# Will this change to a Trainium2 kernel pass its check?

The kernel runs 3 model parts in a row (nomic, lumina, bloom560) on the 8 cores of one Trainium2 chip. It is written with Tile and Bass and kept as a source tree under src/, which a build step joins into one file. The check builds it, runs it in the instruction-level simulator with the race detector on, and compares the outputs with a reference. The source before the change passes.

## The change

~~~diff
--- a/src/bloom/cache.py
+++ b/src/bloom/cache.py
@@ -30,9 +30,12 @@
     rows = "(k p) c -> p k c"
     for i, name in enumerate("qkv"):
         load("b_wqkv", t["b_wqkv"][:, :, 128 * i:128 * (i + 1)], ins[f"bloom560_w_{name}"].rearrange(rows, p=128), after)
-    load("b_wo", t["b_wo"][:, :, :], ins["bloom560_w_o"].rearrange(rows, p=128), after)
     load("b_wu", t["b_wu"][:, :, :], ins["bloom560_w_up"].rearrange(rows, p=128), after)
     load("b_wd", t["b_wd"][:, :, :], ins["bloom560_w_down"].rearrange(rows, p=128), after)
+def out_projection(core, after):
+    view = core.ins["bloom560_w_o"].rearrange("(k p) c -> p k c", p=128)
+    for k in (0, 4):
+        core.stream.load("b_wo", core.t["b_wo"][:, k:k + 4, :], view[:, k:k + 4, :], after)
 def vectors(core):
     ins, p = core.ins, core.params
     for name in ("g_a", "b_a", "g_m", "b_m", "b_q", "b_k", "b_v", "b_o", "b_up"):
--- a/src/bloom/config.py
+++ b/src/bloom/config.py
@@ -8,7 +8,7 @@
     "bloom560_w_q": (None, ABH), "bloom560_w_k": (None, ABH), "bloom560_w_v": (None, ABH),
     "bloom560_b_q": (ABH,), "bloom560_b_k": (ABH,), "bloom560_b_v": (ABH,),
     "bloom560_k_past": (None, ABH, None, None), "bloom560_v_past": (None, ABH, None, None),
-    "bloom560_w_o": (None, ABH), "bloom560_b_o": (ABH,), "bloom560_slope": (ABH,),
+    "bloom560_slope": (ABH,),
     "bloom560_w_up": (None, ABH), "bloom560_b_up": (ABH,), "bloom560_w_down": (ABH, None),
 }
 
--- a/src/bloom/flow.py
+++ b/src/bloom/flow.py
@@ -1,4 +1,5 @@
 from src.bloom import attention as b_att
+from src.bloom import cache as b_cache
 from src.bloom import out as b_out
 from src.bloom import qkv as b_qkv
 def pause(n):
@@ -10,15 +11,15 @@
     yield from b_qkv.project(core)
     b_att.bias(core)
     yield from b_att.scores(core)
+    b_cache.out_projection(core, [core.pe.mark()])
     yield from pause(4)
     yield from b_att.mix(core)
     came = b_att.share(core, exchange)
-    yield from pause(10)
-    came = b_out.project(core, exchange, came)
-    yield from pause(13)
-    yield from b_out.ffn(core, came)
+    yield from pause(14)
+    yield from b_out.project(core, came)
+    yield from b_out.ffn(core)
     yield
     came = b_out.parts(core, exchange)
-    yield from pause(12)
+    yield from pause(14)
     core.y2 = b_out.total(core, came)
 
--- a/src/bloom/out.py
+++ b/src/bloom/out.py
@@ -2,22 +2,27 @@
 from src.common.mm import accumulate
 from src.bloom.config import B, D, FT, KD
 from src.bloom.norm import norm
-def project(core, exchange, came):
+def project(core, came):
     t, v, pe = core.t, core.nc.vector, core.nc.tensor
     bank = core.side.next()
-    ps = bank.take(pe)[:, 0:B]
+    ps = bank.take(pe)[:, 0:KD * B].rearrange("p (m b) -> p m b", b=B)
     core.stream.need(pe, "b_wo")
     came.wait(pe)
-    done = core.pe.by(accumulate(core, ps, [(t["b_wo"][:, k, :], t["b_mixes"][:, k, :]) for k in range(KD)]))
+    for m in range(KD):
+        inst = accumulate(core, ps[:, m, :], [(t["b_wo"][:, k, 128 * m:128 * (m + 1)], t["b_mixes"][:, k, :]) for k in range(KD)])
+        if m % 2 and m < KD - 1:
+            yield
+    done = core.pe.by(inst)
+    yield
     done.wait(v)
-    mark = core.dve.by(v.tensor_scalar_add(t["b_y"][:, :], ps, core.params.col("b_b_o")))
+    bias = core.params.col("b_b_o", 0, KD).unsqueeze(2).to_broadcast([128, KD, B])
+    mark = core.dve.by(v.tensor_add(t["b_y"][:, :, :], ps, bias))
     bank.give(mark)
-    return exchange.post("b_y", lambda r: [(to, t["b_ys"][:, r, :], t["b_y"][:, :]) for to in range(8)], [mark])
-def ffn(core, came):
+    mark.wait(v)
+    core.dve.by(v.tensor_add(t["b_x"][:, :, :], t["b_x"][:, :, :], t["b_y"][:, :, :])).wait(v)
+def ffn(core):
     t, v, pe = core.t, core.nc.vector, core.nc.tensor
-    came.wait(v)
     x = t["b_x"]
-    core.dve.by(v.tensor_add(x[:, :, :], x[:, :, :], t["b_ys"][:, :, :])).wait(v)
     yield from norm(core, x, "b_g_m", "b_b_m")
     bank = core.side.next()
     ps = bank.take(pe)[:, 0:FT * B].rearrange("p (m b) -> p m b", b=B)
--- a/src/bloom/plan.py
+++ b/src/bloom/plan.py
@@ -15,14 +15,13 @@
     a.take("b_P", [128, PAST + 4], BF16)
     Region(core, F1, WO, (L_FFN, END)).take("b_wd", [128, FT, D], BF16)
     c = Region(core, F2 + 6144 + 3072 + 6528, P, (L_FFN, END))
-    c.take("b_wo", [128, KD, 128], BF16)
+    Region(core, KEYS, F1, (B_FFN, END)).take("b_wo", [128, KD, D], BF16)
     c.take("b_parts", [128, D], BF16)
     s = core.t["spare"]
     s.life = (L_FFN, END)
     r = core.t["small"]
     r.life = (N_PREP, END)
     r.take("b_mixes", [128, KD, B], BF16)
-    r.take("b_ys", [128, KD, B], F32)
     s.take("b_xT", [128, KD, B], BF16)
     s.take("b_x", [128, KD, B], F32)
     s.take("b_c", [128, KD, B], F32)
@@ -39,7 +38,7 @@
     s.take("b_PT", [128, 4, 128], BF16)
     s.take("b_mix", [128, B], BF16)
     s.take("b_mid", [128, 2, B], F32)
-    s.take("b_y", [128, B], F32)
+    s.take("b_y", [128, KD, B], F32)
     s.take("b_pre", [128, FT, B], F32)
     s.take("b_hid", [128, FT, B], BF16)
     s.take("b_bias", [1, D], BF16)
--- a/src/lumina/ffn.py
+++ b/src/lumina/ffn.py
@@ -9,8 +9,8 @@
         self.core, self.view, self.slot = core, {}, {}
         self.kept = Ring(Slot(t[f"l_kept{i}"]) for i in range(2))
         self.ring = Ring(Slot(t[f"l_unit{i}"]) for i in range(10))
-        head = [("g", 0), ("u", 0), ("g", 1), ("u", 1), ("d", 0), ("d", 1)]
-        self.order = head + [(n, j) for j in range(2, FT // 2) for n in "gu"] + [("d", j) for j in range(2, FT // 2)]
+        head = [("g", 2), ("u", 2), ("g", 0), ("u", 0), ("g", 1), ("d", 0), ("d", 1), ("u", 1)]
+        self.order = head + [(n, j) for j in range(3, FT // 2) for n in "gu"] + [("d", j) for j in range(2, FT // 2)]
     def load(self, count, after=()):
         first = ((self.core.pid >> 1) & 3) * 2
         for name, j in self.order[:count]:
--- a/src/lumina/flow.py
+++ b/src/lumina/flow.py
@@ -41,21 +41,23 @@
     x2 = l_out.project(core, arrived)
     marks = l_out.normalize(core, x2)
     came, next_came = l_out.share(core, exchange, marks)
-    ready = l_out.join(core, came, next_came)
+    blocks, next_ready = l_out.join(core, came, next_came)
     b_att.prepare(core)
     core.stream.hold(came)
     core.l_units.load(3, core.now())
     b_att.loads(core)
     b_cache.weights(core, [*core.now(), y_came.left])
     l_ffn.start(core)
-    core.warm(core.banks.slot[7], 8)
-    for m in (ready, *marks):
+    core.warm(core.banks.slot[7], 6)
+    for m in (blocks, *marks):
         m.wait(pe)
+    l_ffn.hidden(core, core.l_units, (4, 5))
+    next_ready.wait(pe)
     l_ffn.hidden(core, core.l_units, range(EARLY))
     parts_came = l_ffn.early(core, exchange, core.dve.mark())
     steps = bloom.layer(core, exchange, parts_came, next_came)
     between = lambda: next(steps, None)
-    hid = l_ffn.hidden(core, core.l_units, range(EARLY, FT), between)
+    hid = l_ffn.hidden(core, core.l_units, range(6, FT), between)
     for q in range(len(PIECES)):
         bank, came = l_ffn.down(core, exchange, core.l_units, q, hid, between)
         l_fin.piece(core, exchange, q, bank, came)
--- a/src/lumina/out_proj.py
+++ b/src/lumina/out_proj.py
@@ -78,9 +78,9 @@
     return came, next_came
 def join(core, came, next_came):
     t, v = core.t, core.nc.vector
-    mark = core.dve.by(v.tensor_copy(t["l_H"][:, :, 0:BLOCK], t["l_h2T_own"][:, :, :]))
+    core.dve.by(v.tensor_copy(t["l_H"][:, :, 0:BLOCK], t["l_h2T_own"][:, :, :]))
     came.wait(v)
-    core.dve.by(v.tensor_copy(t["l_H"][:, :, BLOCK:2 * BLOCK], t["l_h2T"][:, :, :]))
+    blocks = core.dve.by(v.tensor_copy(t["l_H"][:, :, BLOCK:2 * BLOCK], t["l_h2T"][:, :, :]))
     next_came[0].wait(v)
-    return core.dve.by(v.tensor_copy(t["l_H"][:, :, 2 * BLOCK:], t["l_h2b"][:, :, :]))
+    return blocks, core.dve.by(v.tensor_copy(t["l_H"][:, :, 2 * BLOCK:], t["l_h2b"][:, :, :]))
 
--- a/src/nomic/flow.py
+++ b/src/nomic/flow.py
@@ -36,23 +36,25 @@
     core.warm(core.banks.slot[4], 8)
     core.ident_ready.wait(pe)
     turn = core.banks.ring(6, 7)
-    prep.turn_x(core, turn, range(5))
+    prep.turn_x(core, turn)
+    came = prep.share_x(core, exchange, [core.dve.mark(), core.act.mark()])
     ready = prep.tables(core)
-    prep.turn_x(core, turn, range(5, 10))
     bulk(core, core.pe.mark())
     prep.turn_tables(core, turn, ready)
     core.cast()
     core.mark_all(pe, v)
     rope = Rope(core, core.t["n_rope_at"], UNIT, "halves", core.banks.ring(0, 1), core.banks.ring(2, 3))
     core.stream.need(pe, "w_kA", "w_qA", "w_B")
-    jobs = [n_qkv.keys_a(core, c) for c in range(4)] + [n_qkv.queries_a(core, c) for c in range(2)] + [n_qkv.single_b(core, c) for c in range(4)]
-    vring = core.banks.ring(4, 5)
-    for i, job in enumerate(jobs):
-        rope.run(job)
-        if i > 1:
-            n_qkv.value(core, vring, i - 2)
+    kinds = {"k": n_qkv.keys_a, "q": n_qkv.queries_a, "s": n_qkv.single_b}
+    vring, tiles = core.banks.ring(4, 5), iter(range(10))
+    for i, (kind, chunk) in enumerate(("k0", "k1", "q0", "q1", "s0", "s1", "k2", "k3", "s2", "s3")):
+        if i == 6:
+            came.wait(pe)
+        rope.run(kinds[kind](core, int(chunk)))
+        if i not in (0, 6):
+            n_qkv.value(core, vring, next(tiles))
     rope.flush()
-    for kt in (8, 9):
+    for kt in tiles:
         n_qkv.value(core, vring, kt)
     core.dve.mark().wait(pe)
     padded.wait(pe)
--- a/src/nomic/inputs.py
+++ b/src/nomic/inputs.py
@@ -2,16 +2,12 @@
 from src.common.heads import columns
 from src.nomic.config import D, MAIN, REST
 def early(core):
-    t, load, pid = core.t, core.stream.load, core.pid
-    sides = (pid & 1, (pid + 1) & 1)
-    for side, h in enumerate(sides):
-        mains = _side(core.ins["nomic_x"][256:, :], h, 4).rearrange("i p c -> p i c")
-        for i in (0, 2):
-            load(f"x{5 * side + i}", t["n_x_nat"][:, 5 * side + i:5 * side + i + 2, 0:D], mains[:, i:i + 2, :])
-        load(f"x{5 * side + 4}", t["n_x_nat"][:, 5 * side + 4, 0:D], _side(core.ins["nomic_x"][0:256, :], h, 1)[0])
-        if side == 0:
-            _projections(core, pid, ("w_kA", "w_qA"))
-    _projections(core, pid, ("w_B", "w_v"))
+    t, load, h = core.t, core.stream.load, core.pid & 1
+    mains = _side(core.ins["nomic_x"][256:, :], h, 4).rearrange("i p c -> p i c")
+    for i in (0, 2):
+        load(f"x{i}", t["n_x_nat"][:, i:i + 2, 0:D], mains[:, i:i + 2, :])
+    load("x4", t["n_x_nat"][:, 4, 0:D], _side(core.ins["nomic_x"][0:256, :], h, 1)[0])
+    _projections(core, core.pid, ("w_kA", "w_qA", "w_B", "w_v"))
 def _side(rows, h, tiles):
     return rows.rearrange("(two i p) c -> two i p c", two=2, i=tiles)[bass.ds(h, 1)].squeeze(0)
 def tables(core):
--- a/src/nomic/plan.py
+++ b/src/nomic/plan.py
@@ -30,7 +30,7 @@
     a.take("n_rs_main", [128, D], BF16, (N_FFN, N_FIN))
     a.take("n_rs_rest", [REST, D], BF16, (N_FFN, N_FIN))
     e = Region(core, F1, F2 + 1024, (N_PREP, N_QKV))
-    e.take("n_xT", [128, KD, T], BF16)
+    e.take("n_xT", [128, 2, KD, OWN], BF16)
     e.take("n_tabT", [128, 2, T], BF16)
     core.t["n_rope_at"] = Region(core, e.at, e.at + 4608, (N_QKV, N_QKV))
     e.take("n_x_nat", [128, 10, D + 256], BF16, (N_PREP, N_PREP))
--- a/src/nomic/prep.py
+++ b/src/nomic/prep.py
@@ -2,12 +2,10 @@
 from src.common.core import BF16
 from src.common.mm import transposes
 from src.nomic.config import BLOCK, D, KD, MAIN, REST
-def _places(tensor, tile):
-    side, i = divmod(tile, 5)
-    at = 4 * BLOCK * side
-    if i < 4:
-        return tensor[:, :, at + BLOCK * i:at + BLOCK * i + MAIN]
-    return tensor[:, :, at:at + 4 * BLOCK].rearrange("p k (i j) -> p k i j", j=BLOCK)[:, :, :, MAIN:]
+def _places(side, tile):
+    if tile < 4:
+        return side[:, :, BLOCK * tile:BLOCK * tile + MAIN]
+    return side.rearrange("p k (i j) -> p k i j", j=BLOCK)[:, :, :, MAIN:]
 def _moved(core, on_dve, out, in_, done):
     if on_dve:
         done.wait(core.nc.vector)
@@ -20,17 +18,19 @@
         out = x[:, :, D + 128 * n:D + 128 * (n + 1)].rearrange("p t (r c) -> p t r c", c=32)
         core.dve.by(v.tensor_copy(out, cs[:, n, :, :].unsqueeze(2).to_broadcast([128, 10, 4, 32])))
     return core.dve.mark()
-def turn_x(core, ring, tiles):
+def turn_x(core, ring):
     t, pe = core.t, core.nc.tensor
-    for tile in tiles:
-        core.stream.need(pe, f"x{tile - tile % 5 % 2 if tile % 5 < 4 else tile}")
+    for tile in range(5):
+        core.stream.need(pe, f"x{tile - tile % 2}")
         bank = ring.next()
         ps = half_words(bank.take(pe))[:, 0:D].rearrange("p (k c) -> p k c", c=128)
         done = core.pe.by(transposes(core, [(ps[:, k, :], t["n_x_nat"][:, tile, 128 * k:128 * (k + 1)]) for k in range(KD)]))
-        out = _places(t["n_xT"], tile)
-        src = ps if tile % 5 < 4 else ps.rearrange("p k (i j) -> p k i j", j=REST)
-        bank.give(_moved(core, tile % 2 == 0, out, src, done))
+        src = ps if tile < 4 else ps.rearrange("p k (i j) -> p k i j", j=REST)
+        bank.give(_moved(core, tile % 2 == 0, _places(t["n_xT"][:, 0, :, :], tile), src, done))
         core.warm(core.banks.slot[4], 2)
+def share_x(core, exchange, marks):
+    xT = core.t["n_xT"]
+    return exchange.post("n_xT", lambda r: [(r ^ 1, xT[:, 1, :, :], xT[:, 0, :, :])], marks)
 def turn_tables(core, ring, ready):
     t, pe = core.t, core.nc.tensor
     ready.wait(pe)
--- a/src/nomic/qkv.py
+++ b/src/nomic/qkv.py
@@ -5,7 +5,8 @@
 def _job(core, cols, chunk, stack, dests):
     t = core.t
     span = slice(UNIT * chunk, UNIT * (chunk + 1))
-    pairs = [(t["n_wqkv"][:, k, cols], t["n_xT"][:, k, span]) for k in range(KD)]
+    at = UNIT * (chunk % 2)
+    pairs = [(t["n_wqkv"][:, k, cols], t["n_xT"][:, chunk // 2, k, at:at + UNIT]) for k in range(KD)]
     tab = t["n_tabT"]
     stack = stack and t[stack][:, span]
     return Job(pairs, tab[:, 0, span], tab[:, 1, span], stack, [(r, 64, d[0:64, h, span]) for r, d, h in dests])
@@ -21,6 +22,7 @@
     core.stream.need(pe, "w_v")
     bank = ring.next()
     ps = bank.take(pe)[:, 0:64 * HEADS]
-    done = core.pe.by(accumulate(core, ps, [(t["n_xT"][:, k, 128 * kt:128 * (kt + 1)], t["n_wqkv"][:, k, 384:576]) for k in range(KD)]))
+    side, at = kt // 5, 128 * (kt % 5)
+    done = core.pe.by(accumulate(core, ps, [(t["n_xT"][:, side, k, at:at + 128], t["n_wqkv"][:, k, 384:576]) for k in range(KD)]))
     bank.give(core.on_act(t["n_V"][:, kt, :, 0:64], ps.rearrange("p (h e) -> p h e", e=64), "Copy", (done,)))
 
~~~

## Review

The diff reshapes n_xT in src/nomic/plan.py to two sides, the second filled by a peer core through share_x. Where does n_xT lie, what lifetimes does its region have, and which tiles use the same bytes before and after?

~~~text
$ cat -n src/nomic/plan.py | sed -n '1,60p'
1	from src.common.arena import Region
2	from src.common.core import BF16, F32
3	from src.common.layout import A, F1, F2, P, W, WO
4	from src.common.norms import Moments
5	from src.common.stages import L_OUT, N_ATT, N_FFN, N_FIN, N_OUT, N_PREP, N_QKV
6	from src.nomic.config import BLOCK, D, FT, HEADS, KD, OWN, REST, T, UNIT
7	def place(core):
8	    w = Region(core, W, A, (N_PREP, N_FFN))
9	    w.take("n_wqkv", [128, KD, 3 * 64 * HEADS], BF16, (N_PREP, N_QKV))
10	    w.take("n_wo", [128, KD, D], BF16, (N_PREP, N_OUT))
11	    w.take("n_wg", [128, KD, FT * 128], BF16)
12	    s = Region(core, w.at, A, (N_QKV, N_ATT))
13	    s.take("n_KA", [128, T], BF16)
14	    s.take("n_QA", [128, OWN], BF16)
15	    core.t["n_att_at"] = s
16	    u = Region(core, WO, F2, (N_ATT, N_FFN))
17	    u.take("n_wu", [128, KD, FT * 128], BF16)
18	    u.take("n_wd", [128, FT, D], BF16)
19	    a = Region(core, A, F1, (N_PREP, N_FIN))
20	    a.take("n_rows", [128, 4, D], BF16)
21	    a.take("n_x_main", [128, D], BF16, (N_PREP, N_OUT))
22	    a.take("n_x_rest", [REST, D], BF16, (N_PREP, N_OUT))
23	    core.t["n_mo"] = [Moments(a, f"n_mo{i}", 2) for i in range(2)]
24	    a.take("n_mixT", [128, KD, BLOCK], BF16, (N_ATT, N_OUT))
25	    a.take("n_mixA", [128, OWN], BF16, (N_ATT, N_OUT))
26	    a.take("n_mixB", [64, OWN], BF16, (N_ATT, N_OUT))
27	    a.take("n_x1_main", [128, D], BF16, (N_OUT, N_FIN))
28	    a.take("n_x1_rest", [REST, D], BF16, (N_OUT, N_FIN))
29	    a.take("n_x1T", [128, 2, KD, BLOCK], BF16, (N_OUT, N_FFN))
30	    a.take("n_rs_main", [128, D], BF16, (N_FFN, N_FIN))
31	    a.take("n_rs_rest", [REST, D], BF16, (N_FFN, N_FIN))
32	    e = Region(core, F1, F2 + 1024, (N_PREP, N_QKV))
33	    e.take("n_xT", [128, KD, T], BF16)
34	    e.take("n_tabT", [128, 2, T], BF16)
35	    core.t["n_rope_at"] = Region(core, e.at, e.at + 4608, (N_QKV, N_QKV))
36	    e.take("n_x_nat", [128, 10, D + 256], BF16, (N_PREP, N_PREP))
37	    e.at += 1024 + 2560
38	    e.take("n_cs", [128, 2, 10, 32], BF16, (N_PREP, N_PREP))
39	    k = Region(core, F2 + 1024, P, (N_PREP, N_ATT))
40	    k.take("n_KT", [128, HEADS, T], BF16)
41	    k.take("n_QT", [128, HEADS, OWN], BF16)
42	    k.take("n_V", [128, T // 128, HEADS, 128], BF16)
43	    core.t["n_sums_at"] = Region(core, k.at, P, (N_QKV, N_ATT))
44	    f = Region(core, F1, WO, (N_FIN, L_OUT))
45	    f.take("n_y_main", [128, D], BF16)
46	    f.take("n_y_rest", [REST, D], BF16)
47	    f.life = (N_OUT, N_OUT)
48	    f.take("n_xhat_main", [128, D], BF16)
49	    f.take("n_xhat_rest", [REST, D], BF16)
50	    h = Region(core, F2, P, (N_FFN, N_FFN))
51	    h.take("n_silu", [128, 2, UNIT], BF16)
52	    m = Region(core, h.at, P, (N_FIN, N_FIN))
53	    m.take("n_mid_main", [128, D], F32)
54	    m.take("n_mid_rest", [REST, D], F32)
55	    h.take("n_hidT", [128, FT, UNIT], BF16)
56	    h.take("n_part_main", [128, D], BF16, (N_FFN, N_FIN))
57	    h.take("n_part_rest", [2 * REST, D], BF16, (N_FFN, N_FIN))
~~~

Lines 32-38 answer the question for n_xT: it starts region e at F1, lives N_PREP to N_QKV, and keeps its KD by T footprint if T is twice OWN; regions f (line 44) and u (line 16) overlap F1 to F2 later. Which instructions run around the new share_x and the wait on came in src/nomic/flow.py, and what follows that reuses e?

~~~text
$ cat -n src/nomic/flow.py | sed -n '1,80p'
1	from src.bloom import cache as b_cache
2	from src.common import consts
3	from src.common.params import Params
4	from src.common.rope import Rope
5	from src.lumina import attention as l_att
6	from src.lumina import ffn as l_ffn
7	from src.lumina import fold as l_fold
8	from src.lumina import handover as l_hand
9	from src.lumina import inputs as l_in
10	from src.lumina import mod as l_mod
11	from src.lumina import prep as l_prep
12	from src.nomic import attention as n_att
13	from src.nomic import ffn as n_ffn
14	from src.nomic import finish as n_fin
15	from src.nomic import inputs as n_in
16	from src.nomic import out_proj as n_out
17	from src.nomic import prep, qkv as n_qkv
18	from src.nomic.config import MAIN, REST, UNIT
19	def begin(core, region):
20	    consts.load(core, region, (1e-05, 1e-06), lambda: n_in.tables(core))
21	    core.params = Params(core, region)
22	    n_in.early(core)
23	def bulk(core, after):
24	    core.stream.hold(after)
25	    for name in ("g_a", "b_a", "g_m", "b_m"):
26	        core.params.vector(f"n_{name}", core.ins[f"nomic_{name}"])
27	    l_in.vectors(core)
28	    b_cache.vectors(core)
29	    n_in.late(core)
30	    l_in.tables(core)
31	    l_in.projections(core)
32	def layer(core, exchange):
33	    pe, v, act = core.nc.tensor, core.nc.vector, core.nc.scalar
34	    core.zeros_ready = core.dve.by(v.memset(core.t["zeros"][:, :], 0.0))
35	    padded = n_att.surround(core)
36	    core.warm(core.banks.slot[4], 8)
37	    core.ident_ready.wait(pe)
38	    turn = core.banks.ring(6, 7)
39	    prep.turn_x(core, turn, range(5))
40	    ready = prep.tables(core)
41	    prep.turn_x(core, turn, range(5, 10))
42	    bulk(core, core.pe.mark())
43	    prep.turn_tables(core, turn, ready)
44	    core.cast()
45	    core.mark_all(pe, v)
46	    rope = Rope(core, core.t["n_rope_at"], UNIT, "halves", core.banks.ring(0, 1), core.banks.ring(2, 3))
47	    core.stream.need(pe, "w_kA", "w_qA", "w_B")
48	    jobs = [n_qkv.keys_a(core, c) for c in range(4)] + [n_qkv.queries_a(core, c) for c in range(2)] + [n_qkv.single_b(core, c) for c in range(4)]
49	    vring = core.banks.ring(4, 5)
50	    for i, job in enumerate(jobs):
51	        rope.run(job)
52	        if i > 1:
53	            n_qkv.value(core, vring, i - 2)
54	    rope.flush()
55	    for kt in (8, 9):
56	        n_qkv.value(core, vring, kt)
57	    core.dve.mark().wait(pe)
58	    padded.wait(pe)
59	    core.pin_table()
60	    n_in.ffn(core, core.now())
61	    l_in.modulation(core)
62	    att = n_att.bound(core)
63	    att.begin((0, 1), [lambda: l_prep.spread(core)])
64	    att.open()
65	    core.act.mark().wait(pe)
66	    att.run()
67	    core.banks.unwide(att.wide)
68	    arrived = n_att.send(core, exchange, att.scaled)
69	    core.warm(core.banks.slot[7], 6)
70	    core.params.turn(core.banks.slot[4])
71	    core.params.ready.wait(act)
72	    scond = l_mod.condition(core)
73	    core.pin_table()
74	    l_prep.turn(core, core.banks.ring(5, 6), core.dve.mark())
75	    tiles = n_out.project(core, arrived)
76	    l_mod.matvec(core, range(5), scond)
77	    marks = n_out.normalize(core, tiles)
78	    came = n_out.send(core, exchange, marks)
79	    mod_came = l_mod.share(core, exchange, l_mod.matvec(core, range(5, 9), scond))
80	    x1 = n_out.natural(core)
~~~

Line 52 of the changed file adds a wait on came only for the PE, while the post reads n_xT side 0 by DMA; the flow lines do not show who guards that source. Where are post, left and the layout marks F1, WO, F2, KEYS, with the sizes that place n_xT and b_wo?

~~~text
$ grep -rnE 'def post|\.left|class (Exchange|Came|Stream|Region|Core|Params)|KEYS|^(F1|F2|WO|W|A|P|[A-Z0-9, ]+) = |def (hold|need|load|vector|now|mark_all|natural|col)\b' src
src/bloom/config.py:1:B, D, FF, E, PAST = 16, 1024, 4096, 64, 512
src/bloom/config.py:2:KD = D // 128
src/bloom/config.py:3:FT = FF // 8 // 128
src/bloom/config.py:4:EPS = 1e-05
src/bloom/config.py:5:SCALE = 0.125
src/bloom/config.py:6:ABH = ("core_a", "core_b", "hbm")
src/bloom/config.py:7:SHARDS = {
src/bloom/plan.py:3:from src.common.layout import F1, F2, KEYS, P, P_WORK, S, WO
src/bloom/plan.py:7:    Region(core, KEYS, F1, (L_QKV, B_ATT)).take("b_KT", [128, B, PAST], BF16)
src/bloom/attention.py:6:TOP, SUM, INV, NEW, SLOPE = range(5)
src/common/params.py:4:class Params:
src/common/params.py:11:    def vector(self, name, vec):
src/common/params.py:30:    def col(self, name, k=0, n=1):
src/common/arena.py:4:BASE, TOP = LOW, 229368
src/common/arena.py:18:class Region:
src/common/core.py:6:F32, BF16 = mybir.dt.float32, mybir.dt.bfloat16
src/common/core.py:7:class Core:
src/common/core.py:25:    def now(self):
src/common/core.py:27:    def mark_all(self, *engs):
src/common/banks.py:3:F32, BF16 = mybir.dt.float32, mybir.dt.bfloat16
src/common/banks.py:4:BANK = 512
src/common/stream.py:2:class Stream:
src/common/stream.py:6:    def load(self, name, out, in_, after=()):
src/common/stream.py:15:    def hold(self, *marks):
src/common/stream.py:18:    def need(self, eng, *names):
src/common/consts.py:6:E = 64
src/common/consts.py:7:STAGING = WO + 33664
src/common/consts.py:32:def load(core, region, epsilons, tables):
src/common/layout.py:1:LOW, W, A, F1, WO, F2, P, S, END = 16512, 26624, 70400, 101248, 109568, 146432, 169728, 226304, 229368
src/common/layout.py:7:KEYS = F1 - 16384
src/common/attention.py:7:SCALE = 0.125
src/common/attention.py:8:MAXROWS = slice(64, 66)
src/common/attention.py:9:LAG, RESUME = 2, 5
src/common/exchange.py:4:ROWS = 4
src/common/exchange.py:16:        self.count, self.left, self.after, self.near_only = count, left, after, near_only
src/common/exchange.py:25:        self.mark.left = Mark(left, left.n)
src/common/exchange.py:51:            pool.remote_dma_fused(batch, local_sem=self.left.sem)
src/common/exchange.py:53:            pool.sem_inc(self.left.sem, max(self.own))
src/common/exchange.py:65:class Exchange:
src/common/exchange.py:68:    def post(self, name, moves, after=(), near_only=False):
(87 lines in all)
~~~

The grep gave layout marks and showed post in src/common/exchange.py line 68 and left at lines 16 to 53, but no release of the source of n_xT. How does post stage descriptors, count arrivals and order the sends, and what does wait or left guard?

~~~text
$ cat -n src/common/exchange.py | sed -n '1,80p'
1	from concourse import bass
2	from src.common.sems import Mark
3	from src.common.topology import RANKS, address, die, engine_masks, rank_of
4	ROWS = 4
5	def _ones(masks):
6	    return sum(bin(m).count("1") for m in masks)
7	def _start(ap):
8	    return ap.start_partition() if str(ap.space).endswith("SB") or "SBUF" in str(ap.space) else 0
9	def _pieces(dst, src, engine, engines):
10	    at = (_start(dst) or _start(src)) // ROWS
11	    runs = sorted(range(engine, src.shape[0] // ROWS, engines), key=lambda j: ((at + j) >> 4, (at + j) & 7))
12	    first = len(runs) * engine // 16 % len(runs)
13	    return [([src[ROWS * j:ROWS * (j + 1)]], dst[ROWS * j:ROWS * (j + 1)]) for j in runs[first:] + runs[:first]]
14	class Post:
15	    def __init__(self, count, left, moves, after, near_only):
16	        self.count, self.left, self.after, self.near_only = count, left, after, near_only
17	        self.moves = [moves(r) for r in range(RANKS)]
18	        self._spread(16)
19	        if not self._even():
20	            self._spread(min(_ones([m]) for masks in self.masks for m in masks))
21	            assert self._even(), (self.came, self.own)
22	        count.n += max(self.came)
23	        left.n += max(self.own)
24	        self.mark = Mark(count, count.n)
25	        self.mark.left = Mark(left, left.n)
26	    def _spread(self, most):
27	        self.masks = [engine_masks(r, [(m[0], m[2].shape[0] // ROWS) for m in self.moves[r]], most, self.near_only) for r in range(RANKS)]
28	        self.own = [_ones(masks) for masks in self.masks]
29	        self.came = [0] * RANKS
30	        for moves, masks in zip(self.moves, self.masks):
31	            for (to, _, _), mask in zip(moves, masks):
32	                self.came[to] += _ones([mask])
33	    def _even(self):
34	        return len(set(self.came) - {0}) == 1 and len(set(self.own) - {0}) == 1
35	    def emit(self, pool, arm):
36	        r = rank_of(arm)
37	        for m in self.after:
38	            pool.wait_ge(m.count.sem, m.n)
39	        batch = []
40	        for (to, dst, src), mask in sorted(zip(self.moves[r], self.masks[r]), key=lambda m: die(m[0][0]) == die(r)):
41	            pa = address(arm, to)
42	            to_core = dict(rid=pa.rid, pnc=pa.pnc, write_sem=self.count.sem)
43	            if len(self.moves[r]) > 1:
44	                batch.append(bass.RemoteDMATransfer(dma_engine_mask=mask, srcs=[src], dsts=[bass.Dst(dst, **to_core)]))
45	                continue
46	            engines = [e for e in range(16) if mask >> e & 1]
47	            for i, e in enumerate(engines):
48	                pieces = [(s, [bass.Dst(d, **to_core)]) for s, d in _pieces(dst, src, i, len(engines))]
49	                batch.append(bass.RemoteDMATransfer(dma_engine_mask=1 << e, pieces=pieces))
50	        if batch:
51	            pool.remote_dma_fused(batch, local_sem=self.left.sem)
52	        else:
53	            pool.sem_inc(self.left.sem, max(self.own))
54	        if not self.came[r]:
55	            pool.sem_inc(self.count.sem, max(self.came))
56	class Chore:
57	    def __init__(self, count, build, after):
58	        self.count, self.build, self.after = count, build, after
59	        count.n += 1
60	        self.mark = Mark(count, count.n)
61	    def emit(self, pool, arm):
62	        for m in self.after:
63	            pool.wait_ge(m.count.sem, m.n)
64	        self.build(pool).then_inc(self.count.sem, 1)
65	class Exchange:
66	    def __init__(self, core):
67	        self.core, self.items = core, []
68	    def post(self, name, moves, after=(), near_only=False):
69	        p = Post(self.core.count(name), self.core.count(name + "_left"), moves, list(after), near_only)
70	        self.items.append(p)
71	        return p.mark
72	    def chore(self, build, after=()):
73	        c = Chore(self.core.pool, build, list(after))
74	        self.items.append(c)
75	        return c.mark
76	    def emit(self):
77	        pool = self.core.nc.gpsimd
78	        counts = {id(p.left): p.left for p in self.items if isinstance(p, Post)}
79	        for arm in pool.switch_core_id(n=256):
80	            for item in self.items:
~~~

In src/nomic/flow.py, bulk (lines 23-31) calls core.stream.hold on the mark passed to it, and line 60 hands core.now() to n_in.ffn. Which engines does core.now cover, and what does core.mark_all order?

~~~text
$ cat -n src/common/core.py | sed -n '1,70p'
1	from concourse import mybir
2	from src.common.arena import Arena
3	from src.common.banks import Banks
4	from src.common.sems import Count
5	from src.common.stream import Stream
6	F32, BF16 = mybir.dt.float32, mybir.dt.bfloat16
7	class Core:
8	    def __init__(self, tc, ins):
9	        nc = self.nc = tc.nc
10	        self.tc, self.ins = tc, {name: tensor[:] for name, tensor in ins.items()}
11	        self.pe, self.act, self.dve = Count(tc, "pe"), Count(tc, "act"), Count(tc, "dve")
12	        self.arena = Arena(nc)
13	        self.banks = Banks(nc)
14	        self.pool = Count(tc, "pool")
15	        landed = {}
16	        self.stream, self.front = Stream(tc, nc.sync, "stream", 12, landed), Stream(tc, nc.scalar, "front", 12, landed)
17	        self.t, self.dram, self.counts, self.alu = {}, {}, {}, mybir.AluOpType
18	    def place(self, name, shape, dtype, offset, life):
19	        self.t[name] = self.arena.place(name, shape, dtype, offset, life)
20	        return self.t[name]
21	    def count(self, name):
22	        if name not in self.counts:
23	            self.counts[name] = Count(self.tc, name)
24	        return self.counts[name]
25	    def now(self):
26	        return [c.mark() for c in (self.pe, self.act, self.dve)]
27	    def mark_all(self, *engs):
28	        for m in self.now():
29	            for eng in engs:
30	                m.wait(eng)
31	    def warm(self, bank, n, columns=512):
32	        ps = bank.take(self.nc.tensor)
33	        self.zeros_ready.wait(self.nc.tensor)
34	        for _ in range(n):
35	            self.nc.tensor.matmul(ps[:, 0:columns], lhsT=self.t["zeros"][:, 0:128], rhs=self.t["zeros"][:, 0:columns], start=True, stop=True)
36	    def pin_table(self):
37	        self.nc.scalar.preload_act_table_set("natural_log_exp_and_others")
38	    def on_pool(self, inst):
39	        return self.pool.by(inst)
40	    def on_act(self, out, in_, func="Copy", after=(), **kw):
41	        for m in after:
42	            m.wait(self.nc.scalar)
43	        return self.act.by(self.nc.scalar.activation(out, in_, getattr(mybir.ActivationFunctionType, func), **kw))
~~~

src/common/exchange.py lines 25 and 51 show left as the outbound source guard, and lines 76-80 emit posts in order on gpsimd; core.now covers PE, ACT and DVE. Which gpsimd work or chore stands ahead of the n_xT post, and which posts and waits on left exist in src/?

~~~text
$ grep -rnE 'on_pool|gpsimd|\.chore\(|\.left\b|\.post\(|\.emit\(|rank_of|n_y_main|n_y_rest|b_KT|b_ys|F1, WO|l_unit|l_H\b|b_bias' src
src/bloom/plan.py:7:    Region(core, KEYS, F1, (L_QKV, B_ATT)).take("b_KT", [128, B, PAST], BF16)
src/bloom/plan.py:16:    Region(core, F1, WO, (L_FFN, END)).take("b_wd", [128, FT, D], BF16)
src/bloom/plan.py:25:    r.take("b_ys", [128, KD, B], F32)
src/bloom/plan.py:45:    s.take("b_bias", [1, D], BF16)
src/bloom/attention.py:45:            accumulate(core, ps[32 * c:32 * (c + 1), :], [(t["b_Q"][:, 4 * c + i, :], t["b_KT"][:, 4 * c + i, :])], start=i == 0, stop=i == 3)
src/bloom/attention.py:98:    return exchange.post("b_mix", lambda r: [(to, t["b_mixes"][:, r, :], t["b_mix"][:, :]) for to in range(8)], [core.mix_ready])
src/bloom/cache.py:19:    out = t["b_KT"][:, 2 * two:2 * two + 2, :].rearrange("p b c -> p (b c)")
src/bloom/cache.py:29:    load("b_bias", t["b_bias"][:, :], ins["bloom560_b_down"].unsqueeze(0), after)
src/bloom/out.py:15:    return exchange.post("b_y", lambda r: [(to, t["b_ys"][:, r, :], t["b_y"][:, :]) for to in range(8)], [mark])
src/bloom/out.py:20:    core.dve.by(v.tensor_add(x[:, :, :], x[:, :, :], t["b_ys"][:, :, :])).wait(v)
src/bloom/out.py:41:    return exchange.post("b_parts", lambda r: [(to, t["b_parts"][B * r:B * (r + 1), :], t["b_part"][:, :]) for to in range(8)], [mark])
src/bloom/out.py:44:    core.stream.need(pe, "b_bias")
src/bloom/out.py:55:        core.pe.by(accumulate(core, ps, [(t["b_ones"][:, :], t["b_bias"][:, cols])], start=False)).wait(v)
src/schedule.py:41:        exchange.emit()
src/common/core.py:38:    def on_pool(self, inst):
src/common/layout.py:1:LOW, W, A, F1, WO, F2, P, S, END = 16512, 26624, 70400, 101248, 109568, 146432, 169728, 226304, 229368
src/common/exchange.py:3:from src.common.topology import RANKS, address, die, engine_masks, rank_of
src/common/exchange.py:16:        self.count, self.left, self.after, self.near_only = count, left, after, near_only
src/common/exchange.py:25:        self.mark.left = Mark(left, left.n)
src/common/exchange.py:36:        r = rank_of(arm)
src/common/exchange.py:51:            pool.remote_dma_fused(batch, local_sem=self.left.sem)
src/common/exchange.py:53:            pool.sem_inc(self.left.sem, max(self.own))
src/common/exchange.py:77:        pool = self.core.nc.gpsimd
src/common/exchange.py:78:        counts = {id(p.left): p.left for p in self.items if isinstance(p, Post)}
src/common/exchange.py:81:                item.emit(pool, arm)
src/common/topology.py:16:def rank_of(arm):
src/common/topology.py:19:    logical = arm.logical - rank_of(arm) + rank
src/nomic/flow.py:94:    lefts = [main_came.left, rest_came.left, *(m.left for m in arrived)]
src/nomic/flow.py:97:    core.l_units = l_ffn.Units(core)
src/nomic/flow.py:102:    core.l_units.load(7, [fed, *lefts])
src/nomic/flow.py:104:    core.l_units.load(2, [*core.kt_ready, *lefts])
src/nomic/plan.py:44:    f = Region(core, F1, WO, (N_FIN, L_OUT))
src/nomic/plan.py:45:    f.take("n_y_main", [128, D], BF16)
src/nomic/plan.py:46:    f.take("n_y_rest", [REST, D], BF16)
src/nomic/finish.py:23:        return [(0, y0[256 + MAIN * b:256 + MAIN * (b + 1), :], t["n_y_main"][:, :]),
src/nomic/finish.py:24:                (0, y0[REST * b:REST * (b + 1), :], t["n_y_rest"][0:REST, :])]
src/nomic/finish.py:25:    return exchange.post("n_y0", moves, marks)
src/nomic/attention.py:5:    t, pool = core.t, core.nc.gpsimd
src/nomic/attention.py:8:        mark = core.on_pool(pool.memset(view, value))
src/nomic/attention.py:32:    return [exchange.post("n_mix_b", moves("B", range(4)), [scaled[1]]), exchange.post("n_mix_a0", moves("A", range(2)), [scaled[3]]),
(75 lines in all)
~~~

The listing shows n_att.surround memsets on the pool ahead and, at line 94 of src/nomic/flow.py, left marks gathered from main_came, rest_came and arrived; it was cut at 40 lines. Lines 44-49 of src/nomic/plan.py put n_xhat and n_y over n_xT side 0. Which engine writes n_xhat in out_proj.py, and after which waits?

~~~text
$ cat -n src/nomic/out_proj.py | sed -n '1,70p'
1	from src.common.banks import half_words
2	from src.common.mm import accumulate, transposes
3	from src.common.norms import rstd, stats
4	from src.nomic.config import BLOCK, D, EPS, KD, MAIN, REST
5	HALF = D // 2
6	ROWS = ((REST, MAIN, "rest"), (MAIN, 0, "main"))
7	def project(core, arrived):
8	    t, pe, c = core.t, core.nc.tensor, core.c
9	    core.stream.need(pe, "n_wo", "n_x_own")
10	    tiles = []
11	    for n, (rows, at, name) in enumerate(ROWS):
12	        for j in range(2):
13	            tiles.append((rows, at, slice(HALF * j, HALF * (j + 1)), name, core.banks.slot[2 * n + j].take(pe)[0:rows, 0:HALF]))
14	    def add(ks, **kw):
15	        for rows, at, cols, _, ps in tiles:
16	            accumulate(core, ps, [(t["n_mixT"][:, k, at:at + rows], t["n_wo"][:, k, cols]) for k in ks], start=False, **kw)
17	            yield core.pe.by(core.last_matmul)
18	    for rows, at, cols, name, ps in tiles:
19	        accumulate(core, ps, [(c["ident"][0:rows, 0:rows], t[f"n_x_{name}"][0:rows, cols])], stop=False)
20	    arrived[0].wait(pe)
21	    list(add((1, 4), stop=False))
22	    for m in arrived[1:]:
23	        m.wait(pe)
24	    marks = list(add((0, 2, 3, 5)))
25	    return [([tiles[2 * n][4], tiles[2 * n + 1][4]], marks[2 * n + 1]) for n in range(2)]
26	def normalize(core, tiles):
27	    t, v, pe = core.t, core.nc.vector, core.nc.tensor
28	    ready = []
29	    for (rows, at, name), (halves, done), mo in zip(ROWS, tiles, t["n_mo"]):
30	        agg = stats(core, mo, rows, halves, [done])
31	        inv = rstd(core, mo, rows, EPS, [agg])
32	        inv.wait(v)
33	        agg.wait(v)
34	        hat = t[f"n_xhat_{name}"]
35	        for j in range(2):
36	            mark = core.dve.by(v.tensor_scalar(hat[0:rows, HALF * j:HALF * (j + 1)], halves[j], mo.mean(rows), mo.inv(rows),
37	                                               core.alu.subtract, core.alu.mult))
38	        for j in range(2):
39	            core.banks.slot[(2 if name == "main" else 0) + j].give(mark)
40	        ready.append(mark)
41	    banks = core.banks.slot[4], core.banks.slot[5]
42	    ps = [half_words(b.take(pe))[:, 0:KD // 2 * BLOCK].rearrange("p (k c) -> p k c", c=BLOCK) for b in banks]
43	    for (rows, at, name), mark in zip(ROWS, ready):
44	        mark.wait(pe)
45	        turned = core.pe.by(transposes(core, [(ps[k % 2][:, k // 2, at:at + rows], t[f"n_xhat_{name}"][0:rows, 128 * k:128 * (k + 1)]) for k in range(KD)]))
46	    turned.wait(v)
47	    for k in range(KD):
48	        out, gain, bias = t["n_x1T"][:, 0, k, :], core.params.col("n_g_a", k), core.params.col("n_b_a", k)
49	        if k % 2:
50	            a = core.on_act(out, ps[1][:, k // 2, :], "Identity", (turned,), scale=gain, bias=bias)
51	        else:
52	            d = core.dve.by(v.tensor_scalar(out, ps[0][:, k // 2, :], gain, bias, core.alu.mult, core.alu.add))
53	    banks[0].give(d)
54	    banks[1].give(a)
55	    return a, d
56	def natural(core):
57	    t, v = core.t, core.nc.vector
58	    core.stream.need(v, "n_rows")
59	    for rows, at, name in ROWS:
60	        hat, x1 = t[f"n_xhat_{name}"], t[f"n_x1_{name}"]
61	        core.dve.by(v.tensor_mul(x1[0:rows, :], hat[0:rows, :], t["n_rows"][0:rows, 0, :])).wait(v)
62	        mark = core.dve.by(v.tensor_add(x1[0:rows, :], x1[0:rows, :], t["n_rows"][0:rows, 1, :]))
63	    return mark
64	def send(core, exchange, marks):
65	    t = core.t
66	    return exchange.post("n_x1T", lambda r: [(r ^ 1, t["n_x1T"][:, 1, :, :], t["n_x1T"][:, 0, :, :])], marks)
~~~

Lines 20-37 show DVE writes n_xhat after PE marks that wait on arrived; no line there waits on the n_xT send's left. From line 68 of src/nomic/flow.py, arrived comes from n_att.send: which ranks send to which, and does any of its arrivals imply that the partner r^1 has received n_xT?

~~~text
$ cat -n src/nomic/attention.py | sed -n '1,50p'
1	from src.common.attention import Attention, constants
2	from src.common.heads import head_slots
3	from src.nomic.config import BLOCK, OWN, T, UNIT
4	def surround(core):
5	    t, pool = core.t, core.nc.gpsimd
6	    for view, value in [*constants(t["n_KT"], t["n_QT"], t["n_V"]), (t["l_ones"][:, :], 1.0)]:
7	        core.pool.mark().wait(pool)
8	        mark = core.on_pool(pool.memset(view, value))
9	    return mark
10	def bound(core):
11	    t = core.t
12	    att = Attention(core, t["n_att_at"], t["n_sums_at"], OWN, UNIT, T, rows_on_dve=True)
13	    def dest(h, cols):
14	        return t["n_mixA"][64 * h:64 * (h + 1), cols] if h < 2 else t["n_mixB"][:, cols]
15	    att.bind(t["n_KT"], t["n_QT"], t["n_KA"], t["n_QA"], t["n_V"], dest, core.banks.wide(0, 2), core.banks.ring(4, 5, 6), core.banks.slot[7])
16	    return att
17	def send(core, exchange, scaled):
18	    t = core.t
19	    def moves(which, blocks):
20	        def of(r):
21	            g, h = divmod(r, 2)
22	            pair, (tile, row) = head_slots(g)
23	            out = []
24	            for i in blocks:
25	                cols = slice(BLOCK * i, BLOCK * (i + 1))
26	                if which == "A":
27	                    out.append((2 * i + h, t["n_mixT"][:, pair, :], t["n_mixA"][:, cols]))
28	                else:
29	                    out.append((2 * i + h, t["n_mixT"][row:row + 64, tile, :], t["n_mixB"][:, cols]))
30	            return out
31	        return of
32	    return [exchange.post("n_mix_b", moves("B", range(4)), [scaled[1]]), exchange.post("n_mix_a0", moves("A", range(2)), [scaled[3]]),
33	            exchange.post("n_mix_a1", moves("A", range(2, 4)), [scaled[5]])]
~~~

Lines 76-80 of src/common/exchange.py opened the emission loop, but did not show what follows each item. Does the loop wait for the outbound completion between items or only at the end, which would order the n_xT source read before n_xhat?

~~~text
$ cat -n src/common/exchange.py | sed -n '76,110p'
76	    def emit(self):
77	        pool = self.core.nc.gpsimd
78	        counts = {id(p.left): p.left for p in self.items if isinstance(p, Post)}
79	        for arm in pool.switch_core_id(n=256):
80	            for item in self.items:
81	                item.emit(pool, arm)
82	            for left in counts.values():
83	                pool.wait_ge(left.sem, left.n)
~~~

The loop waits on the left counts after its last item, lines 82-83; before an item it waits on the marks in that item's after (lines 37-38, 62-63), which for the n_xT post are DVE and ACT marks. The wait at the end cannot guard n_xhat. In src/nomic/attention.py lines 27-29 destinations 2*i+h keep the sender's parity, so arrivals never come from r^1. Does the race detector order a remote DMA's source read by ring position, or only by its local semaphore?

~~~text
$ grep -rnE '[Rr]ace.{0,40}(detect|DMA)|detector|FIFO|in order.{0,40}(queue|ring|DMA)|local_sem' docs
(library or docs, not printed)
~~~

The docs grep did not settle it; docs/trainium-docs/engines/05-dma-engines.md line 131 concerns HWDGE ring order and line 91 completion latency. Open: could a later send from the same gpsimd queue order the n_xT source read, or does the race detector count completion solely through the semaphore?

~~~text
$ grep -rnE '[Rr]ace.{0,80}(DMA|dma|queue|ring|remote)|(DMA|dma|remote|queue|ring).{0,60}\b[Rr]ace\b|remote_dma_fused|local_sem.{0,60}(read|source|src|reus|overwr)' lib/concourse
(library or docs, not printed)
~~~

The grep pointed to lib/concourse/bass_interp.py line 1825, on remote DMA groups in the detector. How does the detector order a group's source read with later groups or accesses?

~~~text
$ cat -n lib/concourse/bass_interp.py | sed -n '1785,1864p'
(library or docs, not printed)
~~~

Queue order did not appear in the lines of lib/concourse/bass_interp.py that were read. Could the unguarded n_xT source meet n_xhat? The lines read leave no other wait between them, so a race is the likely result; the run is to show it.

## Verdict

1. The change loads and turns five x tiles per core and sends n_xT side 0 to rank r^1. Before, every core turned all ten tiles locally, so n_xT was written and read by local engines.
2. Arrival: side 1 is guarded by came.wait(pe) before k2; later PE reads follow it. Closed.
3. n_in.ffn loads after core.now(). Region u starts at WO=109568; side 0 ends at F1+6*640*2=101248+7680=108928, so n_wu misses the outbound source. Closed.
4. Source release: exchange.py signals n_xT_left, and share_x's left is waited on at the end of emit (lines 82-83). The diff adds no wait on n_xT_left.
5. n_xhat_main sits in plan.py lines 44-48 at F1+2*1536=104320, inside side 0. DVE writes it in out_proj.py line 36 after PE marks that follow arrived.
6. arrived comes from destinations 2*i+h, hence from cores of the same parity. Nothing there implies that the send to r^1 has finished. The n_x1T exchange with r^1 comes after n_xhat. This hazard weighs most and likely fires as a race between the send's read and the DVE write.
7. b_wo over b_KT: loads wait for the PE mark after scores, which reads b_KT. Closed apart from other tenants of KEYS. Lumina unit order, the bloom bank and params were not opened; they remain open but weigh less.

Forecast: data race.

## The check

~~~text
tile_stack_nomic_lumina_bloom560.py: 50 modules, 2204 lines
E   concourse.bass_interp.WorkerRaceCondition: Worker process crashed during simulation: 1 (exit code 1), 3 (exit code 1)
E   Worker 1 raised bass_rust.RaceCondition: Single-core race (core 0)
E   WRITE(timed_kernel/n_xhat_rest_130) without proper synchronization with prior op READ(timed_kernel/n_xT_120) that updates n_xT_left to 16, but this WRITE only waited on n_xT_left >= 0. The prior op reads the source of core 0's remote-DMA group 0 and is complete once direction 0 of the group's 32 has arrived (directions are numbered from 0, transfer by transfer: first the read_sems of a transfer's sources on other cores, then the write_sems of its destinations; a group in which some transfer has neither has one more direction, which never arrives): it has arrived; core 1 semaphore 129: arrival value 1, this WRITE is ordered after 0 (semaphore values counted in increments since the start of the program). The prior op is SDMA packets on hostgen queue block 1 (after this core's REBASE #1) engines 0,1,2,3,4,5,6,7,8,9,10,11,12,13,14,15 (#0 on engine 0).
E   Prior Instruction I-5036 :  PL RemoteDMAHostgenTriggerAnt out=[dt.bfloat16@timed_kernel/n_xT_120_set+3840:[[7680, 4], [1, 3840]], dt.bfloat16@timed_kernel/n_xT_120_set+495360:[[7680, 4], [1, 3840]], dt.bfloat16@timed_kernel/n_xT_120_set+34560:[[7680, 4], [1, 3840]], dt.bfloat16@timed_kernel/n_xT_120_set+526080:[[7680, 4], [1, 3840]], dt.bfloat16@timed_kernel/n_xT_120_set+65280:[[7680, 4], [1, 3840]], dt.bfloat16@timed_kernel/n_xT_120_set+556800:[[7680, 4], [1, 3840]], dt.bfloat16@timed_kernel/n_xT_120_set+96000:[[7680, 4], [1, 3840]], dt.bfloat16@timed_kernel/n_xT_120_set+587520:[[7680, 4], [1, 3840]], dt.bfloat16@timed_kernel/n_xT_120_set+126720:[[7680, 4], [1, 3840]], dt.bfloat16@timed_kernel/n_xT_120_set+618240:[[7680, 4], [1, 3840]], dt.bfloat16@timed_kernel/n_xT_120_set+157440:[[7680, 4], [1, 3840]], dt.bfloat16@timed_kernel/n_xT_120_set+648960:[[7680, 4], [1, 3840]], dt.bfloat16@timed_kernel/n_xT_120_set+188160:[[7680, 4], [1, 3840]], dt.bfloat16@timed_kernel/n_xT_120_set+679680:[[7680, 4], [1, 3840]], dt.bfloat16@timed_kernel/n_xT_120_set+218880:[[7680, 4], [1, 3840]], dt.
E   Current Instruction I-1597 : DVE TensorScalarPtr wait:S[dve]>=131 out=[dt.bfloat16@timed_kernel/n_xhat_rest_130_set:[[768, 32], [1, 384]]] in=[dt.float32@psum_all_set:[[4096, 32], [1, 384]], dt.float32@timed_kernel/n_mo0_mv_107_set:[[2, 32], [1, 1]], dt.float32@timed_kernel/n_mo0_rstd_108_set:[[1, 32], [1, 1]]] op0=AluOpType.subtract reverse0=False op1=AluOpType.mult reverse1=False apply_transpose=False is_tensor_scalar_addr=False is_scalar_tensor_tensor=False is_tensor_tensor_scan=False negate_second_output=False  update:S[dve]++1 layer=timed_kernel
E   Prior READ AP: PhysicalAccessPattern(ap=[[7680, 4], [1, 3840]], offset=0, dtype=dt.bfloat16, dynamic_ap_info=None, memref='timed_kernel/n_xT_120', memsetref='timed_kernel/n_xT_120_set', shape_register=None, bass_ap=None)
E   Current WRITE AP: PhysicalAccessPattern(ap=[[768, 32], [1, 384]], offset=0, dtype=dt.bfloat16, dynamic_ap_info=None, memref='timed_kernel/n_xhat_rest_130', memsetref='timed_kernel/n_xhat_rest_130_set', shape_register=None, bass_ap=None)
E   Shadow view of prior READ:87
E   Shadow view of current WRITE:783
E   Prior Instruction Traceback:
E     File "test_sim_stack_nomic_lumina_bloom560.py", line 1161, in test_tile_stack_nomic_lumina_bloom560
E       _rtest()
E     File "test_sim_stack_nomic_lumina_bloom560.py", line 867, in test_tile_stack_nomic_lumina_bloom560
E       _ret = tile_stack_nomic_lumina_bloom560_kernel(tc, ins, outs)
E     File "src/main.py:8, in tile_stack_nomic_lumina_bloom560_kernel
E       schedule__run(tc, ins, outs)
E     File "src/schedule.py:41, in schedule__run
E       exchange.emit()
E     File "src/common/exchange.py:81, in emit
E       item.emit(pool, arm)
E     File "src/common/exchange.py:51, in emit
E       pool.remote_dma_fused(batch, local_sem=self.left.sem)
E     File "concourse/bass.py", line 778, in checked
E   Current Instruction Traceback:
E     File "test_sim_stack_nomic_lumina_bloom560.py", line 1161, in test_tile_stack_nomic_lumina_bloom560
E       _rtest()
E     File "test_sim_stack_nomic_lumina_bloom560.py", line 867, in test_tile_stack_nomic_lumina_bloom560
E       _ret = tile_stack_nomic_lumina_bloom560_kernel(tc, ins, outs)
E     File "src/main.py:8, in tile_stack_nomic_lumina_bloom560_kernel
E       schedule__run(tc, ins, outs)
E     File "src/schedule.py:40, in schedule__run
E       lumina_flow__layer(core, exchange, *nomic_flow__layer(core, exchange))
E     File "src/nomic/flow.py:79, in nomic_flow__layer
E       marks = nomic_out_proj__normalize(core, tiles)
E     File "src/nomic/out_proj.py:36, in nomic_out_proj__normalize
E       mark = core.dve.by(v.tensor_scalar(hat[0:rows, nomic_out_proj__HALF * j:nomic_out_proj__HALF * (j + 1)], halves[j], mo.mean(rows), mo.inv(rows),
E   caused by RuntimeError: in instruction I-1597: OpDebugInfo(OpDebugInfoData { op_name: None, tensorizer_id: None, filename: Some("tile_stack_nomic_lumina_bloom560.py"), lineno: Some(1870), bass_funcname: Some("nomic_out_proj__normalize"), kernel_name: Some("test_tile_stack_nomic_lumina_bloom560:timed_kernel"), 
E   (The other workers' errors are in this exception's `raised`, and on stderr.)
1 failed
~~~

## Finding the cause

The run confirmed the race at src/nomic/out_proj.py line 36: the DVE write of n_xhat_rest is ordered after n_xT_left at 0 where 16 is needed. Do the other worker errors in check.log name other tiles that write over the n_xT source?

~~~text
$ grep -rnE 'without proper synchronization|RaceCondition|Error|uninitialized|potentially conflicting' check.log
17:RuntimeError: in instruction I-1597: OpDebugInfo(OpDebugInfoData { op_name: None, tensorizer_id: None, filename: Some("tile_stack_nomic_lumina_bloom560.py"), lineno: Some(1870), bass_funcname: Some("nomic_out_proj__normalize"), kernel_name: Some("test_tile_stack_nomic_lumina_bloom5
33:bass_rust.RaceCondition: Single-core race (core 2)
79:RuntimeError: in instruction I-1597: OpDebugInfo(OpDebugInfoData { op_name: None, tensorizer_id: None, filename: Some("tile_stack_nomic_lumina_bloom560.py"), lineno: Some(1870), bass_funcname: Some("nomic_out_proj__normalize"), kernel_name: Some("test_tile_stack_nomic_lumina_bloom5
95:bass_rust.RaceCondition: Single-core race (core 0)
153:E   concourse.bass_interp.WorkerRaceCondition: Worker process crashed during simulation: 1 (exit code 1), 3 (exit code 1)
154:E   Worker 1 raised bass_rust.RaceCondition: Single-core race (core 0)
155:E   WRITE(timed_kernel/n_xhat_rest_130) without proper synchronization with prior op READ(timed_kernel/n_xT_120) that updates n_xT_left to 16, but this WRITE only waited on n_xT_left >= 0. The prior op reads the source of core 0's remote-DMA group 0 and is complete once direction 0 of the group's 32 has arrived (di
196:E   caused by RuntimeError: in instruction I-1597: OpDebugInfo(OpDebugInfoData { op_name: None, tensorizer_id: None, filename: Some("tile_stack_nomic_lumina_bloom560.py"), lineno: Some(1870), bass_funcname: Some("nomic_out_proj__normalize"), kernel_name: Some("test_tile_stack_nomi
~~~

The message names n_xT_left as the semaphore to wait on, and src/common/exchange.py line 25 of the earlier read gives each post mark a left mark. Where is Mark.wait defined, and which other tiles start in the bytes from F1 up to WO?

~~~text
$ grep -rnE 'Region\(|class Mark|def wait|wait_ge' src
src/bloom/plan.py:7:    Region(core, KEYS, F1, (L_QKV, B_ATT)).take("b_KT", [128, B, PAST], BF16)
src/bloom/plan.py:8:    Region(core, P, P + 16384, (L_OUT, B_ATT)).take("b_V", [128, B, 2, 256], BF16)
src/bloom/plan.py:9:    Region(core, WO, F2, (N_FIN, N_FIN)).take("b_K", [128, B, 2, 256], BF16)
src/bloom/plan.py:10:    Region(core, P_WORK, P_WORK + 6144, (L_FFN, END)).take("b_wqkv", [128, KD, 384], BF16)
src/bloom/plan.py:11:    a = Region(core, P_WORK + 9216, S, (L_FFN, END))
src/bloom/plan.py:16:    Region(core, F1, WO, (L_FFN, END)).take("b_wd", [128, FT, D], BF16)
src/bloom/plan.py:17:    c = Region(core, F2 + 6144 + 3072 + 6528, P, (L_FFN, END))
src/bloom/plan.py:18:    Region(core, KEYS, F1, (B_FFN, END)).take("b_wo", [128, KD, D], BF16)
src/bloom/plan.py:46:    e = Region(core, F2 + 6144, F2 + 15744, (B_FFN, END))
src/schedule.py:30:    region = Region(core, LOW, W, (N_PREP, END))
src/common/consts.py:43:    staged = _load(core, Region(core, STAGING, STAGING + 2560, (N_PREP, N_PREP)), "const", narrow)
src/common/exchange.py:38:            pool.wait_ge(m.count.sem, m.n)
src/common/exchange.py:63:            pool.wait_ge(m.count.sem, m.n)
src/common/exchange.py:83:                pool.wait_ge(left.sem, left.n)
src/common/sems.py:1:class Mark:
src/common/sems.py:4:    def wait(self, eng):
src/common/sems.py:15:    def wait(self, eng, n):
src/common/sems.py:18:            eng.wait_ge(self.sem, n)
src/nomic/plan.py:8:    w = Region(core, W, A, (N_PREP, N_FFN))
src/nomic/plan.py:12:    s = Region(core, w.at, A, (N_QKV, N_ATT))
src/nomic/plan.py:16:    u = Region(core, WO, F2, (N_ATT, N_FFN))
src/nomic/plan.py:19:    a = Region(core, A, F1, (N_PREP, N_FIN))
src/nomic/plan.py:32:    e = Region(core, F1, F2 + 1024, (N_PREP, N_QKV))
src/nomic/plan.py:35:    core.t["n_rope_at"] = Region(core, e.at, e.at + 4608, (N_QKV, N_QKV))
src/nomic/plan.py:39:    k = Region(core, F2 + 1024, P, (N_PREP, N_ATT))
src/nomic/plan.py:43:    core.t["n_sums_at"] = Region(core, k.at, P, (N_QKV, N_ATT))
src/nomic/plan.py:44:    f = Region(core, F1, WO, (N_FIN, L_OUT))
src/nomic/plan.py:50:    h = Region(core, F2, P, (N_FFN, N_FFN))
src/nomic/plan.py:52:    m = Region(core, h.at, P, (N_FIN, N_FIN))
src/lumina/plan.py:8:    w = Region(core, W, W + 9 * 6144, (L_QKV, L_FFN))
src/lumina/plan.py:11:    w = Region(core, FFN_STATE + 18432, F2, (L_FFN, L_FFN))
src/lumina/plan.py:14:    Region(core, WO, F2, (L_QKV, L_OUT)).take("l_wo", [128, KD, D], BF16)
src/lumina/plan.py:15:    Region(core, P, P_FOLDED, (N_PREP, N_FFN)).take("l_wraw", [128, KD, 3 * 64 * HEADS], BF16)
src/lumina/plan.py:16:    Region(core, P_FOLDED, P_MOD, (N_FFN, L_QKV)).take("l_wf", [128, KX, 3 * 64 * HEADS], BF16)
src/lumina/plan.py:17:    Region(core, P_MOD, P_TABLES, (N_PREP, N_OUT)).take("l_wmod", [128, KD, MODS * 128], BF16)
src/lumina/plan.py:19:    e = Region(core, P_TABLES, S, (N_PREP, N_ATT))
src/lumina/plan.py:21:    Region(core, P_TABLES, S, (N_FFN, L_OUT)).take("l_m2", [128, D], BF16)
src/lumina/plan.py:25:    Region(core, P_WORK, S, (N_FFN, N_FFN)).take("l_fold", [128, 2, 3 * 64 * HEADS], F32)
src/lumina/plan.py:26:    Region(core, P_WORK, S, (N_FIN, N_FIN)).take("l_xn", [128, D // 2], BF16)
src/lumina/plan.py:27:    Region(core, P_MOD, P_WORK, (N_FIN, L_QKV)).take("l_xnT", [128, 8, KX, BLOCK], BF16)
(52 lines in all)
~~~

The traceback runs through src/nomic/flow.py line 79 into normalize; the diff never reads the left mark of came from share_x. Which lines between the loop and normalize stand in the changed file, and is came rebound before them?

~~~text
$ cat -n src/nomic/flow.py | sed -n '32,108p'
32	def layer(core, exchange):
33	    pe, v, act = core.nc.tensor, core.nc.vector, core.nc.scalar
34	    core.zeros_ready = core.dve.by(v.memset(core.t["zeros"][:, :], 0.0))
35	    padded = n_att.surround(core)
36	    core.warm(core.banks.slot[4], 8)
37	    core.ident_ready.wait(pe)
38	    turn = core.banks.ring(6, 7)
39	    prep.turn_x(core, turn)
40	    came = prep.share_x(core, exchange, [core.dve.mark(), core.act.mark()])
41	    ready = prep.tables(core)
42	    bulk(core, core.pe.mark())
43	    prep.turn_tables(core, turn, ready)
44	    core.cast()
45	    core.mark_all(pe, v)
46	    rope = Rope(core, core.t["n_rope_at"], UNIT, "halves", core.banks.ring(0, 1), core.banks.ring(2, 3))
47	    core.stream.need(pe, "w_kA", "w_qA", "w_B")
48	    kinds = {"k": n_qkv.keys_a, "q": n_qkv.queries_a, "s": n_qkv.single_b}
49	    vring, tiles = core.banks.ring(4, 5), iter(range(10))
50	    for i, (kind, chunk) in enumerate(("k0", "k1", "q0", "q1", "s0", "s1", "k2", "k3", "s2", "s3")):
51	        if i == 6:
52	            came.wait(pe)
53	        rope.run(kinds[kind](core, int(chunk)))
54	        if i not in (0, 6):
55	            n_qkv.value(core, vring, next(tiles))
56	    rope.flush()
57	    for kt in tiles:
58	        n_qkv.value(core, vring, kt)
59	    core.dve.mark().wait(pe)
60	    padded.wait(pe)
61	    core.pin_table()
62	    n_in.ffn(core, core.now())
63	    l_in.modulation(core)
64	    att = n_att.bound(core)
65	    att.begin((0, 1), [lambda: l_prep.spread(core)])
66	    att.open()
67	    core.act.mark().wait(pe)
68	    att.run()
69	    core.banks.unwide(att.wide)
70	    arrived = n_att.send(core, exchange, att.scaled)
71	    core.warm(core.banks.slot[7], 6)
72	    core.params.turn(core.banks.slot[4])
73	    core.params.ready.wait(act)
74	    scond = l_mod.condition(core)
75	    core.pin_table()
76	    l_prep.turn(core, core.banks.ring(5, 6), core.dve.mark())
77	    tiles = n_out.project(core, arrived)
78	    l_mod.matvec(core, range(5), scond)
79	    marks = n_out.normalize(core, tiles)
80	    came = n_out.send(core, exchange, marks)
81	    mod_came = l_mod.share(core, exchange, l_mod.matvec(core, range(5, 9), scond))
82	    x1 = n_out.natural(core)
83	    fold = l_fold.Fold(core, mod_came)
84	    hid = n_ffn.hidden(core, [came, *marks], fold.between)
85	    main_came, rest_came = n_ffn.sibling(core, exchange, hid)
86	    core.pin_table()
87	    x1.wait(pe)
88	    main, rest = n_ffn.own(core, main_came, rest_came)
89	    fed = core.pe.mark()
90	    b_cache.load_keys(core, [fed])
91	    y_main = n_fin.normalize(core, 0, MAIN, "main", *main)
92	    own = l_hand.turn(core, core.banks.slot[4], l_hand.normalize(core, y_main))
93	    near, far = l_hand.share(core, exchange, own)
94	    l_fold.biases(core).wait(act)
95	    y_rest = n_fin.normalize(core, 1, REST, "rest", *rest)
96	    lefts = [main_came.left, rest_came.left, *(m.left for m in arrived)]
97	    core.l_padded = l_att.surround(core, exchange, [*core.now(), *lefts])
98	    y_came = n_fin.gather(core, exchange, [y_main, y_rest, far])
99	    core.l_units = l_ffn.Units(core)
100	    l_fold.gates(core)
101	    banks = core.banks.ring(0, 1, 2, 3)
102	    core.kt_ready = [b_cache.turn(core, banks, two) for two in range(8)][-2:]
103	    core.stream.hold(far)
104	    core.l_units.load(7, [fed, *lefts])
105	    l_in.out_projection(core, core.kt_ready)
106	    core.l_units.load(2, [*core.kt_ready, *lefts])
107	    return (own, *near), far, y_came
~~~

Lines 40 and 79-80 of src/nomic/flow.py show came from share_x is not rebound until after normalize, and the printed lines of check.log name n_xhat_rest as the written tile for core 0 (line 155) and give no tile for core 2. Does Mark.wait in src/common/sems.py skip a wait it believes already satisfied?

~~~text
$ cat -n src/common/sems.py | sed -n '1,30p'
1	class Mark:
2	    def __init__(self, count, n):
3	        self.count, self.n = count, n
4	    def wait(self, eng):
5	        self.count.wait(eng, self.n)
6	class Count:
7	    def __init__(self, tc, name):
8	        self.sem, self.n, self.passed = tc.alloc_semaphore(name), 0, {}
9	    def by(self, inst, step=1):
10	        inst.then_inc(self.sem, step)
11	        self.n += step
12	        return Mark(self, self.n)
13	    def mark(self):
14	        return Mark(self, self.n)
15	    def wait(self, eng, n):
16	        key = str(eng.engine)
17	        if n > self.passed.get(key, 0):
18	            eng.wait_ge(self.sem, n)
19	            self.passed[key] = n
20	class Slot:
21	    def __init__(self, view):
22	        self.view, self.owed = view, []
23	    def take(self, *engs):
24	        for mark in self.owed:
25	            for eng in engs:
26	                mark.wait(eng)
27	        return self.view
28	    def give(self, *marks):
29	        self.owed = list(marks)
30	class Ring:
~~~

src/common/sems.py lines 15-19 issue wait_ge whenever the engine has not yet passed the count, so DVE gets a real wait on n_xT_left. The patch puts that wait before normalize in src/nomic/flow.py. Does the kernel then pass, or does another access remain unordered?

The detector names the DVE write of n_xhat_rest (src/nomic/out_proj.py line 36) against the remote send's read of n_xT, complete at n_xT_left 16; the write is ordered after 0. src/nomic/plan.py places n_xT at F1 and the n_xhat tiles in region f, also from F1, inside side 0. The change made side 0 a DMA source through share_x at src/nomic/flow.py line 40. Line 52 waits on arrivals for PE, not on left, and emit waits on left after its last item. The waits on arrived before normalize count sends from cores of equal parity (src/nomic/attention.py lines 27-29), so nothing orders the send to r^1 before n_xhat.

~~~diff
--- a/src/nomic/flow.py
+++ b/src/nomic/flow.py
@@ -76,6 +76,7 @@
     l_prep.turn(core, core.banks.ring(5, 6), core.dve.mark())
     tiles = n_out.project(core, arrived)
     l_mod.matvec(core, range(5), scond)
+    came.left.wait(v)
     marks = n_out.normalize(core, tiles)
     came = n_out.send(core, exchange, marks)
     mod_came = l_mod.share(core, exchange, l_mod.matvec(core, range(5, 9), scond))
~~~

The DVE wait on n_xT_left orders both n_xhat writes after the send's source read, and the race at out_proj.py line 36 should go. The kernel likely passes; the unopened bloom and lumina parts are the remaining uncertainty.

~~~text
tile_stack_nomic_lumina_bloom560.py: 50 modules, 2205 lines
Relative error of output 0 in the simulator: 4.426e-03
Relative error of output 1 in the simulator: 5.023e-03
Relative error of output 2 in the simulator: 6.402e-03
1 passed
~~~

## Why

The change makes n_xT side 0 the source of a remote send to rank r^1 (share_x in src/nomic/prep.py). src/nomic/plan.py places n_xT and, later, the n_xhat tiles in regions that both start at F1. In src/nomic/flow.py, came.wait(pe) covers arrival in side 1; the semaphore for the outgoing read is n_xT_left. The waits on arrived before normalize concern n_mix sends to ranks 2*i+h, which keep the sender's parity. The failing run named DVE's write of n_xhat_rest, ordered after n_xT_left at 0 where 16 was due. Adding came.left.wait(v) before normalize, alone, made the check pass.

In these versions, writing n_xhat over n_xT held where n_xT was no send source or DVE first waited on n_xT_left, and failed where it was a source without that wait.

Read before the verdict: src/nomic/plan.py:1-60, src/nomic/flow.py:1-80, src/common/exchange.py:1-80, src/common/core.py:1-70, src/nomic/out_proj.py:1-70, src/nomic/attention.py:1-50, src/common/exchange.py:76-110, lib/concourse/bass_interp.py:1785-1864.
